# Will this change to a Trainium2 kernel pass its check?

The kernel runs 3 model parts in a row (starcoder3, gmlpb, pe) on the 8 cores of one Trainium2 chip. It is written with Tile and Bass and kept as a source tree under src/, which a build step joins into one file. The check builds it, runs it in the instruction-level simulator with the race detector on, and compares the outputs with a reference. The source before the change passes.

## The change

~~~diff
--- a/src/common/arena.py
+++ b/src/common/arena.py
@@ -8,8 +8,8 @@
     "mixed": 4,
     "beside": (5, 6, 7),
     "first_norm": (0, 1, 2, 3, 4),
-    "queries": (0, 1, 2, 3, 4, 5),
-    "rotation": (6, 7),
+    "queries": (2, 3, 4, 5, 6, 7),
+    "rotation": (0, 1),
     "turn_a": (1, 2, 3),
     "hidden": (0, 1, 2, 3, 4, 5),
     "sums_b": (6, 7),
--- a/src/common/attention.py
+++ b/src/common/attention.py
@@ -1,9 +1,9 @@
 from src.common.flip import flip
 from src.common.softmax import exponent, scale_rows
 class Tile:
-    def __init__(self, query, keys, masks, value, n, out, bank, last):
+    def __init__(self, query, keys, masks, value, n, out, bank, last, written=lambda: None):
         self.query, self.keys, self.masks, self.value, self.n = query, keys, masks, value, n
-        self.out, self.bank, self.last = out, bank, last
+        self.out, self.bank, self.last, self.written = out, bank, last, written
 class Attention:
     def __init__(self, k, scores, weights, turned, banks, small):
         self.k, self.scores, self.weights, self.turned, self.banks, self.small = k, scores, weights, turned, banks, small
@@ -13,6 +13,7 @@
         k, width, keys = self.k, 128 * tile.n, tile.keys()
         scores = k.bank(self.scores.take(k.PE))[:, 0:width]
         view = scores if len(keys.shape) == 2 else scores.rearrange("q (t c p) -> q t c p", c=8, p=16)
+        k.PE.wait(tile.written())
         last = k.pe.matmul(view, tile.query(), keys, start=True, stop=not tile.masks)
         for i, (at, mask) in enumerate(tile.masks):
             cols = scores[:, 128 * at : 128 * at + 128]
--- a/src/common/rope.py
+++ b/src/common/rope.py
@@ -7,7 +7,7 @@
         raw = k.mem[self.raws.take(k.ACT)][:, 0 : psum.shape[-1]]
         k.ACT.wait(ready)
         return raw, k.ACT.mark(k.act.activation(raw, psum, ACT.Identity, bias=bias, scale=scale))
-    def finish(self, out, raw, ready, cos, sin, view=lambda ap: ap):
+    def finish(self, out, raw, ready, cos, sin, view=lambda ap: ap, at=None):
         k, n = self.k, cos.shape[-1]
         bank = k.bank(self.banks.take(k.PE))[:, 0:n]
         k.PE.wait(ready)
@@ -21,6 +21,7 @@
         k.DVE.wait_own()
         self.banks.free(free)
         done = k.DVE.mark(k.dve.tensor_tensor(out, t1, t2, OP.add))
-        self.raws.free([turned, free], self.raws.at)
+        if at is not None:
+            self.raws.free([turned, free], at)
         return done
 
--- a/src/gmlpb/layer.py
+++ b/src/gmlpb/layer.py
@@ -20,13 +20,11 @@
 def block(k, b, x, meet, late):
     m = k.mem
     rows.stats(k, b, x)
-    k.rest.fill("gm_norm")
+    k.rest.fill(f"gm_norm{b}")
     rows.turn(k, b, x)
     meet.gather(m[f"gm_h{b}"][:], m["gm_h_own"][:], "R q b t -> S q b R t")
     rows.add_bias(k, b, x)
     k.rest.fill("gm_h")
-    if b == 0:
-        positions.constants(k, 1)
     features.gates(k, b)
     stats, all_ = m["gm_stats"][:].rearrange("p t s -> p (t s)"), m[f"gm_allstats{b}"][:]
     meet.gather(all_.rearrange("p c t s -> p c (t s)"), stats, "R p f -> S p R f")
@@ -34,7 +32,9 @@
     features.values(k, b)
     if b:
         enter.tables(k)
-    k.rest.fill("gm_stats")
+    else:
+        positions.constants(k, 1)
+    k.rest.fill(f"gm_stats{b}")
     features.normalize(k, b)
     features.mix(k, b)
     features.output(k, b)
--- a/src/pe/qkv.py
+++ b/src/pe/qkv.py
@@ -29,8 +29,7 @@
                 copied = k.ACT.mark(k.act.activation(value[:], psum, ACT.Identity, bias=k.vec("pe_b_v"), scale=1.0))
                 k.over(copied, 2)
         for name, raw, at, point in begun:
-            raws.at = at
-            rotation.finish(m[f"pe_{name}"][:], raw, point, cos, sin)
+            rotation.finish(m[f"pe_{name}"][:], raw, point, cos, sin, at=at)
         k.PE.wait(copied)
         view, turned = flip(k, 5, [value[:, P * i : P * i + P] for i in range(TILES)], m["ident"][:], P)
         k.ACT.wait(turned)
--- a/src/schedule.py
+++ b/src/schedule.py
@@ -15,7 +15,7 @@
     k.stream, k.side_stream = Stream(k, "sp", k.sp, 12), Stream(k, "act", k.act, 5)
     with k.tc.manual_schedule():
         program(k)
-GAPS = {"upA": 0, "low": 3, "gm_norm": 1, "gm_h": 3, "gm_stats": 2, "gm_parts": 2}
+GAPS = {"upA": 0, "low": 3, "gm_norm0": 2, "gm_norm1": 1, "gm_h": 3, "gm_stats0": 1, "gm_stats1": 2, "gm_parts": 2}
 GAPS |= {"pe_norm": 1, "pe_h": 5, "pe_qkv": 2, "pe_parts": 1, "pe_h2": 4}
 def program(k):
     k.rest = Rest(k, GAPS)
--- a/src/starcoder3/attend.py
+++ b/src/starcoder3/attend.py
@@ -4,10 +4,10 @@
 from src.common.parts import Parts
 from src.common.weave import run as run_woven
 from src.common.weave import weave
-from src.starcoder3.config import COLS, HEADS, P, TILES, WINDOW_TILES
+from src.starcoder3.config import A, B, COLS, HEADS, P, TILES, WINDOW_TILES
 OUT = BANKS["mixed"]
-def query_tile(k, t, head):
-    m, first = k.mem, max(0, t - WINDOW_TILES + 1)
+def query_tile(k, t, head, ready):
+    m, first, chunk = k.mem, max(0, t - WINDOW_TILES + 1), A if t < B.first else B
     n, bank = t - first + 1, OUT
     return Tile(
         query=lambda: m["sc_q"][:, head, P * t : P * t + P],
@@ -18,24 +18,26 @@
         out=lambda: k.bank(bank)[:, P * head : P * head + P],
         bank=bank,
         last=head == HEADS - 1,
+        written=lambda: [ready[head, chunk], ready["k", chunk]],
     )
 def project(k, parts, t, j, ready=None):
     m, cols = k.mem, slice(512 * j, 512 * j + 512)
     pairs = [(m["sc_mix"][:, h, P * t : P * t + P], m[f"sc_wo{h}"][:, cols]) for h in range(HEADS)]
     parts.group(f"sc_part{t}", m[f"sc_part{t}"][:, cols], pairs, ready)
 class Woven:
-    def __init__(self, k):
-        self.k, self.extra = k, []
+    def __init__(self, k, queries):
+        self.k, self.extra, self.queries = k, [], queries
         weights, turned = Ring([f"sc_p{i}" for i in range(3)]), Ring([f"sc_pT{i}" for i in range(3)])
         self.att = Attention(k, Ring(BANKS["scores"]), weights, turned, Ring(BANKS["turned"]), k.mem["small"])
+        queries.rotation.banks = self.att.banks
         self.banks = Ring(BANKS["beside"])
         self.parts = Parts(k, self.banks)
-        steps = [query_tile(k, t, head) for t in range(TILES) for head in range(HEADS)]
+        steps = [query_tile(k, t, head, queries.ready) for t in range(TILES) for head in range(HEADS)]
         self.it = weave(k, self.att, steps, HEADS, self.mixed_out, self.pieces)
     def pieces(self, i):
         late = i - HEADS - 2
         if late < 0:
-            return []
+            return self.queries.jobs(i, self.banks)
         t, first = late // HEADS, 2 * (late % HEADS)
         work = [lambda mixed, j=j: project(self.k, self.parts, t, j, mixed[t]) for j in (first, first + 1)]
         return work + [self.extra.pop(0) for _ in range(min(2, len(self.extra)))]
--- a/src/starcoder3/layer.py
+++ b/src/starcoder3/layer.py
@@ -14,7 +14,7 @@
 from src.starcoder3.config import A, B, COLS, LAST, TILES, UP_BLOCKS
 def first_loads(k):
     k.stream.send(loads.rows(k))
-    k.side_stream.send([loads.affine(k), loads.vectors(k), loads.rotation(k), loads.bias_kv(k)])
+    k.side_stream.send([loads.affine(k)])
     k.stream.send([load for g in range(4) for load in loads.w_kv(k, g)])
     k.stream.send([loads.w_q(k, g) for g in range(4)], max_dma_last_dim=768)
 def other_vectors(k):
@@ -28,6 +28,7 @@
         table(k, ACT.Exp)
         warm(k, 28, "start")
         ln1.affine(k)
+        k.side_stream.send([loads.bias_kv(k), loads.vectors(k), loads.rotation(k)])
         ln1.run(k)
         ln1.send(k, meet)
         kv.run(k)
@@ -40,10 +41,11 @@
     other_vectors(k)
     for c in (A, B):
         residual.add_bias(k, c, "b_o")
-    q.run(k)
+    k.queries = q.Queries(k)
+    k.queries.run()
     k.stream.send([loads.w_up(k, 3)])
 def attention(k):
-    m, woven = k.mem, attend.Woven(k)
+    m, woven = k.mem, attend.Woven(k, k.queries)
     outs = [m[f"sc_recv{t}"][:] for t in range(TILES)] + [m[f"sc_h2{c.name}{half}"][:] for c in (A, B) for half in range(2)]
     with meeting(k, outs) as meet:
         woven.run("sc_att0", 11)
--- a/src/starcoder3/ln1.py
+++ b/src/starcoder3/ln1.py
@@ -33,7 +33,7 @@
         k.ACT.mark(k.act.copy(out, view.rearrange("p j (i g) -> p i g j", g=PIECES)))
 def vectors(k):
     with section(k, "sc_vectors"):
-        turn_vectors(k, 0, 4, scaled=[("sc_b_q", SCALE)])
+        turn_vectors(k, 0, 5, scaled=[("sc_b_q", SCALE)])
 def send(k, meet):
     for g in range(len(GROUPS)):
         meet.gather_turned(k.mem[f"sc_h{g}"][:], k.mem[f"sc_h_own{g}"])
@@ -41,12 +41,12 @@
     m = k.mem
     with section(k, "sc_tables"):
         for i, name in enumerate(("sc_cos", "sc_sin")):
-            view = k.bank16(4 + i)[:, 0:TOKENS].rearrange("d (j p) -> d j p", p=P)
+            view = k.bank16(i)[:, 0:TOKENS].rearrange("d (j p) -> d j p", p=P)
             for half in range(2):
                 for j in range(TILES):
                     block = m["sc_rot_raw"][:, i, j, :]
                     turned = k.pe.transpose(view[64 * half : 64 * half + 64, j, :], block, m["ident"][:])
             k.ACT.wait(k.PE.mark(turned))
             out = m[name][:].rearrange("d (p j) -> d j p", p=P)
-            k.over(k.ACT.mark(k.act.copy(out, view)), name, 4 + i)
+            k.over(k.ACT.mark(k.act.copy(out, view)), name, i)
 
--- a/src/starcoder3/plan.py
+++ b/src/starcoder3/plan.py
@@ -23,7 +23,8 @@
     at("sc_n2A", [A.rows, WIDTH], BF16, RB, ("sc_collectA", "sc_collectA"))
     at("sc_n2B", [48, WIDTH], BF16, RB + SLOT, ("sc_collectA", "sc_upA"))
     for t in range(TILES):
-        at(f"sc_part{t}", [128, WIDTH], BF16, RB + SLOT * t, ("sc_att", "sc_att" if t < 2 else "sc_collectA"))
+        part = ("sc_collectA" if t == 4 else "sc_att", "sc_att" if t < 2 else "sc_collectA")
+        at(f"sc_part{t}", [128, WIDTH], BF16, RB + SLOT * t, part)
         at(f"sc_recv{t}", [128, WIDTH], BF16, RC + SLOT * t, ("sc_att", "sc_collectA"))
         at(f"sc_low_part{t}", [128, 512], BF16, RB + SLOT * t, ("sc_upB", "gm_0"))
         at(f"sc_low_recv{t}", [128, 512], BF16, RC + SLOT * t, ("sc_upA", "gm_0"))
@@ -59,7 +60,6 @@
     at("sc_v_dup", [ROWS, 8, 128], BF16, RC + 3 * SLOT, ("start", "sc_kv"))
     at("sc_rot_raw", [128, 2, TILES, 64], BF16, RC + 3 * SLOT + 2048, ("start", "sc_ln1"))
     at("vec_rows0", [128, 128], BF16, RC + 3 * SLOT + 4608, ("start", "sc_q"))
-    at("sc_k_raw", [128, 8, ROWS], BF16, RC + 4 * SLOT, ("start", "sc_q"))
 def attention(at, places):
     s = places["att"]
     at("sc_q", [128, HEADS, TOKENS], BF16, s, ("sc_q", "sc_att"))
@@ -68,10 +68,12 @@
     for i in range(3):
         at(f"sc_p{i}", [128, 512], BF16, s + 6400 + 1024 * i, ("sc_att", "sc_att"))
         at(f"sc_pT{i}", [128, 512], BF16, s + 9472 + 1024 * i, ("sc_att", "sc_att"))
-        at(f"sc_raw{i}", [128, 384], BF16, s + 6400 + 768 * i, ("sc_q", "sc_q"))
+    for i in range(3):
+        at(f"sc_raw{i}", [128, 384], BF16, RB + 4 * SLOT + 768 * i, ("sc_q", "sc_att"))
     for i in range(4):
-        at(f"sc_turn{i}", [128, 384], BF16, s + 8704 + 768 * i, ("sc_q", "sc_q"))
+        at(f"sc_turn{i}", [128, 384], BF16, RB + 4 * SLOT + 2304 + 768 * i, ("sc_q", "sc_att"))
+    at("sc_k_raw", [128, 8, ROWS], BF16, places["bias0"] + 1024, ("start", "sc_att"))
     at("sc_mix", [128, HEADS, TOKENS], BF16, places["mix"], ("sc_att", "sc_collectA"))
-    at("sc_cos", [128, TOKENS], BF16, places["h2own"], ("start", "sc_q"))
-    at("sc_sin", [128, TOKENS], BF16, places["h2own"] + 1280, ("start", "sc_q"))
+    at("sc_cos", [128, TOKENS], BF16, places["h2own"], ("start", "sc_att"))
+    at("sc_sin", [128, TOKENS], BF16, places["h2own"] + 1280, ("start", "sc_att"))
 
--- a/src/starcoder3/q.py
+++ b/src/starcoder3/q.py
@@ -2,41 +2,59 @@
 from src.common.order import Ring, section
 from src.common.rope import Rotation
 from src.common.rows import by_tile, natural
-from src.starcoder3.config import CHUNKS, GROUPS, HEADS, KT, LAST, P, SCALE
-def group(k, pair, g):
-    m, (head, c, bank) = k.mem, pair
-    out, first = by_tile(k.bank(bank)[:, 0 : c.size]), sum(GROUPS[:g])
+from src.starcoder3.config import A, B, CHUNKS, GROUPS, HEADS, KT, LAST, P, SCALE
+def bank_of(head, chunk):
+    return BANKS["queries"][head + HEADS * CHUNKS.index(chunk)]
+def group(k, head, c, g):
+    m = k.mem
+    out, first = by_tile(k.bank(bank_of(head, c))[:, 0 : c.size]), sum(GROUPS[:g])
     for i in range(GROUPS[g]):
         kt = first + i
         w = m[f"sc_wq{kt // 6}"][:, kt % 6, P * head : P * head + P]
         moving = natural(m[f"sc_h{g}"][:, :, i, :], c.first, c.n)
         product = k.pe.matmul(out, w, moving, start=kt == 0, stop=kt == KT - 1)
     return k.PE.mark(product)
-def run(k):
-    m = k.mem
-    with section(k, "sc_q"):
-        pairs = [(head, c, BANKS["queries"][2 * head + i]) for head in range(HEADS) for i, c in enumerate(CHUNKS)]
-        for g in range(LAST):
-            for pair in pairs:
-                group(k, pair, g)
-        raws, banks = Ring([f"sc_raw{i}" for i in range(3)]), Ring(BANKS["rotation"])
-        rotation = Rotation(k, "half_turn", raws, [f"sc_turn{i}" for i in range(4)], banks)
-        for c in CHUNKS:
-            raw, cols = natural(m["sc_k_raw"][:], c.first, c.n), c.cols
-            rotation.finish(m["sc_kT"][:, cols], raw, None, m["sc_cos"][:, cols], m["sc_sin"][:, cols], by_tile)
-        begun = None
-        for pair in pairs + [None]:
-            if pair:
-                head, c, bank = pair
-                ready, psum = group(k, pair, LAST), k.bank(bank)[:, 0 : c.size]
-            if begun:
-                (h, b), (raw, at, point) = begun
-                raws.at = at
-                out = m["sc_q"][:, h, b.cols]
-                rotation.finish(out, raw, point, m["sc_cos"][:, b.cols], m["sc_sin"][:, b.cols])
-            if pair:
-                raw, point = rotation.start(psum, ready, k.vec("sc_b_q", head), SCALE)
-                begun = (head, c), (raw, raws.at, point)
-                k.over(point, bank)
-        banks.over(k)
+class Queries:
+    def __init__(self, k):
+        self.k, self.raws, self.begun = k, Ring([f"sc_raw{i}" for i in range(3)]), []
+        self.rotation = Rotation(k, "half_turn", self.raws, [f"sc_turn{i}" for i in range(4)], Ring(BANKS["rotation"]))
+        self.ready = {}
+    def start(self, head, c):
+        k, ready = self.k, group(self.k, head, c, LAST)
+        psum = k.bank(bank_of(head, c))[:, 0 : c.size]
+        raw, point = self.rotation.start(psum, ready, k.vec("sc_b_q", head), SCALE)
+        self.begun.append((head, c, raw, self.raws.at, point))
+        return point
+    def finish(self):
+        m, (head, c, raw, at, point) = self.k.mem, self.begun.pop(0)
+        out, cos, sin = m["sc_q"][:, head, c.cols], m["sc_cos"][:, c.cols], m["sc_sin"][:, c.cols]
+        self.ready[head, c] = self.rotation.finish(out, raw, point, cos, sin, at=at)
+    def keys(self, c):
+        m = self.k.mem
+        raw, out, cos, sin = natural(m["sc_k_raw"][:], c.first, c.n), m["sc_kT"], m["sc_cos"], m["sc_sin"]
+        self.ready["k", c] = self.rotation.finish(out[:, c.cols], raw, None, cos[:, c.cols], sin[:, c.cols], by_tile)
+    def run(self):
+        k = self.k
+        with section(k, "sc_q"):
+            for g in range(LAST):
+                for c in CHUNKS:
+                    for head in range(HEADS):
+                        group(k, head, c, g)
+            for head in range(HEADS):
+                k.over(self.start(head, A), bank_of(head, A))
+                if head:
+                    self.finish()
+            self.keys(A)
+            self.finish()
+            self.rotation.banks.over(k)
+    def jobs(self, i, banks):
+        def start(mixed):
+            banks.free(self.start(i, B), at=i)
+        def finish(mixed):
+            self.finish()
+        def keys(mixed):
+            self.keys(B)
+        if i < HEADS:
+            return [start, finish] if i else [start]
+        return [finish, keys] if i == HEADS else []
 
~~~

## Review

The change moves query banks, the rotation, the raw tiles and several loads. Where does src/starcoder3/plan.py place each tile, and over which sections does each live?

~~~text
$ cat -n src/starcoder3/plan.py | sed -n '1,76p'
1	from src.common.kern import BF16, F32
2	from src.starcoder3.config import A, B, CHUNKS, COLS, GROUPS, HALF, HEADS, KT, P, PIECE, PIECES, ROWS, TILES, TOKENS, UP_BLOCKS, WIDTH
3	SLOT = 6144
4	RA, RB, RC, RD, RE, RF, S = 0, 31232, 61952, 92672, 129536, 147968, 166400
5	def place(k, s):
6	    at = k.mem.place
7	    weights(at)
8	    first_norm(at)
9	    for i, c in enumerate(CHUNKS):
10	        at(f"sc_x1{c.name}", [c.rows, WIDTH], BF16, s + 6144 * i, ("start", "end"))
11	    s += 12288
12	    at("sc_bias_kv", [1, 512], BF16, s, ("start", "sc_kv"))
13	    places = {"bias0": s, "att": s + 4096, "mix": s + 16640, "h2own": s + 20480, "end": s + 24320}
14	    attention(at, places)
15	    for h in range(2):
16	        at(f"sc_h2A_own{h}", [128, HALF, A.rows], BF16, places["bias0"] + 2048 + 768 * h, ("sc_collectA", "sc_upA"))
17	        own = places["end"] + 3200 if h else places["h2own"] + 2560
18	        at(f"sc_h2B_own{h}", [128, HALF, B.rows], BF16, own, ("sc_collectA", "sc_upA"))
19	        at(f"sc_h2A{h}", [128, 8, HALF, A.rows], BF16, RA + 6400 * h, ("sc_collectA", "sc_upA"))
20	        at(f"sc_h2B{h}", [128, 8, HALF, B.rows], BF16, RA + 12800 + 9216 * h, ("sc_collectA", "sc_upB"))
21	    at("sc_hidA", [128, UP_BLOCKS, 256], BF16, places["att"], ("sc_upA", "gm_1"))
22	    at("sc_hidB", [128, UP_BLOCKS, 384], BF16, places["att"] + 3072, ("sc_upA", "pe_in"))
23	    at("sc_n2A", [A.rows, WIDTH], BF16, RB, ("sc_collectA", "sc_collectA"))
24	    at("sc_n2B", [48, WIDTH], BF16, RB + SLOT, ("sc_collectA", "sc_upA"))
25	    for t in range(TILES):
26	        at(f"sc_part{t}", [128, WIDTH], BF16, RB + SLOT * t, ("sc_att", "sc_att" if t < 2 else "sc_collectA"))
27	        at(f"sc_recv{t}", [128, WIDTH], BF16, RC + SLOT * t, ("sc_att", "sc_collectA"))
28	        at(f"sc_low_part{t}", [128, 512], BF16, RB + SLOT * t, ("sc_upB", "gm_0"))
29	        at(f"sc_low_recv{t}", [128, 512], BF16, RC + SLOT * t, ("sc_upA", "gm_0"))
30	        at(f"sc_high_part{t}", [128, 512 * (COLS - 1)], BF16, RB + SLOT * t + 1024, ("gm_0", "pe_in"))
31	        at(f"sc_high_recv{t}", [128, 512 * (COLS - 1)], BF16, RD + 5120 * t, ("gm_0", "end"))
32	    at("sc_affine", [128, 4, KT], F32, places["end"] + 2560, ("start", "sc_upA"))
33	    at("vec_rows1", [128, 128], BF16, places["end"] + 2944, ("start", "sc_upA"))
34	    at("sc_affine_raw", [4 * PIECES, P * PIECE], BF16, RC + 4 * SLOT + 1280, ("start", "sc_ln1"))
35	    at("sc_y0", [ROWS, 512], BF16, places["end"], ("gm_0", "end"))
36	    return places
37	def weights(at):
38	    for g in range(4):
39	        at(f"sc_wk{g}", [128, 6, 256], BF16, RB + SLOT * g, ("start", "sc_kv"))
40	        at(f"sc_wv{g}", [128, 6, 256], BF16, RB + SLOT * g + 3072, ("start", "sc_kv"))
41	        at(f"sc_wq{g}", [128, 6, 384], BF16, RE + 4608 * g, ("start", "sc_q"))
42	        at(f"sc_wup{g}", [128, 6, 768], BF16, RD + 9216 * g, ("sc_att" if g == 3 else "start", "sc_upB"))
43	    for h in range(HEADS):
44	        at(f"sc_wo{h}", [128, WIDTH], BF16, RF + SLOT * h, ("start", "sc_collectA"))
45	    for b in range(UP_BLOCKS):
46	        base, first = (RE, "sc_att") if b < 3 else (RF, "sc_upA")
47	        at(f"sc_wdown{b}", [128, WIDTH], BF16, base + SLOT * (b % 3), (first, "gm_1"))
48	def first_norm(at):
49	    at("sc_x_0", [ROWS, WIDTH // 2], BF16, RC, ("start", "sc_ln1"))
50	    at("sc_x_1", [ROWS, WIDTH // 2], BF16, RB + 4 * SLOT, ("start", "sc_ln1"))
51	    at("sc_n", [ROWS, WIDTH], BF16, RC + SLOT, ("start", "sc_ln1"))
52	    own, slots = RC + 2 * SLOT, (RA, RA + 6400, RA + 12800, RA + 22016, RD + 27648)
53	    for g, n in enumerate(GROUPS):
54	        at(f"sc_h_own{g}", [128, n, ROWS], BF16, own, ("start", "sc_kv"))
55	        at(f"sc_h{g}", [128, 8, n, ROWS], BF16, slots[g], ("start", "sc_q"))
56	        own += 160 * n
57	    at("sc_k_rows", [ROWS, 256], BF16, RC + 2 * SLOT + 3840, ("start", "sc_kv"))
58	    at("sc_k_dup", [128, 8, ROWS], BF16, RC + 2 * SLOT + 4352, ("start", "sc_kv"))
59	    at("sc_v_dup", [ROWS, 8, 128], BF16, RC + 3 * SLOT, ("start", "sc_kv"))
60	    at("sc_rot_raw", [128, 2, TILES, 64], BF16, RC + 3 * SLOT + 2048, ("start", "sc_ln1"))
61	    at("vec_rows0", [128, 128], BF16, RC + 3 * SLOT + 4608, ("start", "sc_q"))
62	    at("sc_k_raw", [128, 8, ROWS], BF16, RC + 4 * SLOT, ("start", "sc_q"))
63	def attention(at, places):
64	    s = places["att"]
65	    at("sc_q", [128, HEADS, TOKENS], BF16, s, ("sc_q", "sc_att"))
66	    at("sc_kT", [128, TOKENS], BF16, s + 3840, ("sc_q", "sc_att"))
67	    at("sc_v", [128, TILES, 128], BF16, s + 5120, ("sc_kv", "sc_att"))
68	    for i in range(3):
69	        at(f"sc_p{i}", [128, 512], BF16, s + 6400 + 1024 * i, ("sc_att", "sc_att"))
70	        at(f"sc_pT{i}", [128, 512], BF16, s + 9472 + 1024 * i, ("sc_att", "sc_att"))
71	        at(f"sc_raw{i}", [128, 384], BF16, s + 6400 + 768 * i, ("sc_q", "sc_q"))
72	    for i in range(4):
73	        at(f"sc_turn{i}", [128, 384], BF16, s + 8704 + 768 * i, ("sc_q", "sc_q"))
74	    at("sc_mix", [128, HEADS, TOKENS], BF16, places["mix"], ("sc_att", "sc_collectA"))
75	    at("sc_cos", [128, TOKENS], BF16, places["h2own"], ("start", "sc_q"))
76	    at("sc_sin", [128, TOKENS], BF16, places["h2own"] + 1280, ("start", "sc_q"))
~~~

The plan lines gave places and lives: sc_h4 lies at RD + 27648 until sc_q, where sc_wup3 starts at sc_att, and sc_wq0 to sc_wq3 end at sc_q, while the changed jobs would run start in sc_att. How do the banks and the memory places in src/common/arena.py work, and how are lives enforced?

~~~text
$ cat -n src/common/arena.py | sed -n '1,42p'
1	import math
2	from concourse import mybir
3	from src.stages import WHEN
4	SLAB = 207 * 1024
5	BANKS = {
6	    "scores": (0, 1),
7	    "turned": (2, 3),
8	    "mixed": 4,
9	    "beside": (5, 6, 7),
10	    "first_norm": (0, 1, 2, 3, 4),
11	    "queries": (0, 1, 2, 3, 4, 5),
12	    "rotation": (6, 7),
13	    "turn_a": (1, 2, 3),
14	    "hidden": (0, 1, 2, 3, 4, 5),
15	    "sums_b": (6, 7),
16	    "turn_b": (0, 1, 6, 7),
17	    "low": (4, 5, 6),
18	    "rest": (6, 7),
19	}
20	class Placed:
21	    def __init__(self, name, handle, touch):
22	        self.name, self.handle, self.touch, self.shape = name, handle, touch, handle.shape
23	    def __getitem__(self, key):
24	        self.touch(self.name, self.handle)
25	        return self.handle[key]
26	class Arena:
27	    def __init__(self, nc, touch):
28	        self.nc, self.touch = nc, touch
29	        self.base = -(-nc.sbuf_base // 32) * 32
30	        nc.alloc_sbuf_tensor("arena", [128, SLAB], mybir.dt.uint8)
31	        self.placed, self.tensors = [], {}
32	    def place(self, name, shape, dtype, offset, life):
33	        size, life = math.prod(shape[1:]) * mybir.dt.size(dtype), (WHEN[life[0]], WHEN[life[1]])
34	        assert offset % 32 == 0 and offset + size <= SLAB, (name, offset, size)
35	        for other, at, length, lives in self.placed:
36	            apart = at + length <= offset or offset + size <= at or lives[1] < life[0] or life[1] < lives[0]
37	            assert apart, f"{name} {offset, size, life} meets {other} {at, length, lives}"
38	        self.placed.append((name, offset, size, life))
39	        handle = self.nc.alloc_sbuf_tensor_at(name, list(shape), dtype, offset=self.base + offset)
40	        self.tensors[name] = Placed(name, handle, self.touch)
41	    def __getitem__(self, name):
42	        return self.tensors[name]
~~~

arena.py showed that lives are compared only when placing. Open hazards: jobs in sc_att reading sc_h4 and sc_wq3 after their lives, and query banks held past sc_q. In what order does src/starcoder3/layer.py send sc_wup3?

~~~text
$ cat -n src/starcoder3/layer.py | sed -n '1,80p'
1	from src.common.arena import BANKS
2	from src.common.exchange import meeting
3	from src.common.order import Ring, section
4	from src.common.parts import Parts
5	from src.common.kern import ACT
6	from src.common.setup import table, warm
7	from src.gmlpb import layer as gm_layer
8	from src.gmlpb import loads as gm_loads
9	from src.gmlpb import positions as gm_positions
10	from src.gmlpb.config import BLOCKS as GM_BLOCKS
11	from src.gmlpb.config import OWN as GM_OWN
12	from src.pe import loads as pe_loads
13	from src.starcoder3 import attend, down, kv, ln1, loads, q, residual, up
14	from src.starcoder3.config import A, B, COLS, LAST, TILES, UP_BLOCKS
15	def first_loads(k):
16	    k.stream.send(loads.rows(k))
17	    k.side_stream.send([loads.affine(k), loads.vectors(k), loads.rotation(k), loads.bias_kv(k)])
18	    k.stream.send([load for g in range(4) for load in loads.w_kv(k, g)])
19	    k.stream.send([loads.w_q(k, g) for g in range(4)], max_dma_last_dim=768)
20	def other_vectors(k):
21	    name, dmas = k.vec.loads(1, gm_loads.vectors(k) + pe_loads.vectors(k))
22	    dmas += k.vec.own_loads(1, gm_loads.own_vectors(k), GM_BLOCKS, GM_OWN)
23	    k.stream.send([(name, dmas)] + gm_loads.biases(k))
24	def queries(k):
25	    m = k.mem
26	    outs = [m[f"sc_h{g}"][:] for g in range(LAST + 1)] + [m["sc_k_raw"][:], m["sc_v"][:]]
27	    with meeting(k, outs, refills=False) as meet:
28	        table(k, ACT.Exp)
29	        warm(k, 28, "start")
30	        ln1.affine(k)
31	        ln1.run(k)
32	        ln1.send(k, meet)
33	        kv.run(k)
34	        kv.send(k, meet)
35	        ln1.vectors(k)
36	        ln1.tables(k)
37	    k.stream.hold([f"sc_h{LAST}"])
38	    k.stream.send(loads.residual(k))
39	    k.stream.send([loads.w_o(k, h) for h in range(3)] + [loads.w_up(k, g) for g in range(3)])
40	    other_vectors(k)
41	    for c in (A, B):
42	        residual.add_bias(k, c, "b_o")
43	    q.run(k)
44	    k.stream.send([loads.w_up(k, 3)])
45	def attention(k):
46	    m, woven = k.mem, attend.Woven(k)
47	    outs = [m[f"sc_recv{t}"][:] for t in range(TILES)] + [m[f"sc_h2{c.name}{half}"][:] for c in (A, B) for half in range(2)]
48	    with meeting(k, outs) as meet:
49	        woven.run("sc_att0", 11)
50	        attend.send(k, meet, [0, 1])
51	        def sum_piece(mixed, j):
52	            residual.collect_piece(k, A, j, woven.banks)
53	        woven.run("sc_att1", 2)
54	        woven.extra = [lambda mixed, j=j: sum_piece(mixed, j) for j in range(COLS)]
55	        woven.parts.evacuate_by(("act",))
56	        woven.run("sc_att2", 1)
57	        attend.send(k, meet, [2])
58	        k.stream.hold(["sc_recv2"])
59	        k.stream.send([loads.w_down(k, b) for b in range(3)])
60	        woven.run("sc_att3", 2)
61	        residual.norm(k, A)
62	        woven.run("sc_att4", 1)
63	        parts = Parts(k, Ring(BANKS["rest"]), ("act",))
64	        def last_pieces(half):
65	            attend.project(k, parts, TILES - 1, half)
66	            parts.banks.over(k)
67	        residual.turn_and_send(k, A, meet, BANKS["turn_a"], last_pieces)
68	        with section(k, "sc_att5"):
69	            for j in range(2, COLS):
70	                attend.project(k, parts, TILES - 1, j)
71	            parts.banks.over(k)
72	        attend.send(k, meet, range(3, TILES))
73	        residual.add_bias(k, A, "b_down")
74	        gm_layer.vectors(k)
75	        up.blocks(k, A, 0)
76	        sum_b(k)
77	        up.blocks(k, A, 1, range(3))
78	        residual.turn_and_send(k, B, meet, BANKS["turn_b"])
79	        up.blocks(k, A, 1, range(3, UP_BLOCKS))
80	        residual.add_bias(k, B, "b_down")
~~~

layer.py line 44 sends sc_wup3 before woven.run at line 49. What are GROUPS, LAST, KT and the chunks A and B in src/starcoder3/config.py, which fix the group that start reads?

~~~text
$ cat -n src/starcoder3/config.py | sed -n '1,29p'
1	P = 128
2	TOKENS, WIDTH, HIDDEN, CORES = 640, 3072, 6144, 8
3	HEADS, DIM = 3, 128
4	SCALE = 0.088388348
5	KT = WIDTH // P
6	TILES, WINDOW_TILES = 5, 4
7	UP_BLOCKS = HIDDEN // CORES // P
8	PIECE = 6
9	PIECES = KT // PIECE
10	GROUPS = (5, 5, 5, 5, 4)
11	LAST = len(GROUPS) - 1
12	HALF = KT // 2
13	COLS = WIDTH // 512
14	ROWS = 16 * TILES
15	class Chunk:
16	    def __init__(self, name, first, n):
17	        self.name, self.first, self.n = name, first, n
18	        self.size, self.rows = P * n, 16 * n
19	        self.tiles = range(first, first + n)
20	        self.cols = slice(P * first, P * first + self.size)
21	        self.at = slice(first, first + n)
22	A, B = Chunk("A", 0, 2), Chunk("B", 2, 3)
23	CHUNKS = (A, B)
24	def piece(rows, g):
25	    return rows[:, P * PIECE * g : P * PIECE * (g + 1)]
26	def block(rows, b):
27	    return piece(rows, b // PIECE).rearrange("r (p j) -> r j p", j=PIECE)[:, b % PIECE, :]
28	def group_of(groups):
29	    return [(g, i) for g, n in enumerate(groups) for i in range(n)]
~~~

config.py gave LAST = 4, so start for chunk B reads sc_h4. How does src/common/weave.py call the pieces, and in which order with the attention steps?

~~~text
$ cat -n src/common/weave.py | sed -n '1,33p'
1	from src.common.order import section
2	def weave(k, att, steps, heads, mixed_out, pieces, act_turns=lambda i: i % 3 == 2):
3	    mixed, n = {}, len(steps)
4	    for i in range(n + 2):
5	        work = list(pieces(i))
6	        for following in ([steps[0]] if i == 0 else []) + steps[i + 1 : i + 2]:
7	            att.begin(following)
8	        if i < n:
9	            att.middle(steps[i])
10	        for piece in work[: len(work) // 2]:
11	            piece(mixed)
12	        if 0 < i <= n:
13	            att.turn(steps[i - 1], act_turns(i))
14	        for piece in work[len(work) // 2 :]:
15	            piece(mixed)
16	        if i > 1:
17	            before = steps[i - 2]
18	            done = att.product(before)
19	            if before.last:
20	                u = (i - 2) // heads
21	                out, psum = mixed_out(u)
22	                k.ACT.wait(done)
23	                mixed[u] = att.out_credit[before.bank] = k.ACT.mark(k.act.copy(out, psum))
24	        yield i
25	    return mixed
26	def run(k, name, att, banks, iterations, it, mix):
27	    with section(k, name):
28	        for _ in range(iterations):
29	            next(it)
30	        att.over()
31	        banks.over(k)
32	        ends = [(line, line.count, k.section_id) for line in (k.PE, k.ACT) if line.count]
33	        k.over(ends, mix, *(bank for bank in att.outs if bank in k.touched))
~~~

weave.py showed that step 6 begins at i = 5. How do Woven, mixed_out and run in src/starcoder3/attend.py use and free banks?

~~~text
$ cat -n src/starcoder3/attend.py | sed -n '1,50p'
1	from src.common.arena import BANKS
2	from src.common.attention import Attention, Tile
3	from src.common.order import Ring
4	from src.common.parts import Parts
5	from src.common.weave import run as run_woven
6	from src.common.weave import weave
7	from src.starcoder3.config import COLS, HEADS, P, TILES, WINDOW_TILES
8	OUT = BANKS["mixed"]
9	def query_tile(k, t, head):
10	    m, first = k.mem, max(0, t - WINDOW_TILES + 1)
11	    n, bank = t - first + 1, OUT
12	    return Tile(
13	        query=lambda: m["sc_q"][:, head, P * t : P * t + P],
14	        keys=lambda: m["sc_kT"][:, P * first : P * t + P],
15	        masks=[(n - 1, "causal")] + ([(0, "window")] if n == WINDOW_TILES else []),
16	        value=lambda j: m["sc_v"][:, first + j, :],
17	        n=n,
18	        out=lambda: k.bank(bank)[:, P * head : P * head + P],
19	        bank=bank,
20	        last=head == HEADS - 1,
21	    )
22	def project(k, parts, t, j, ready=None):
23	    m, cols = k.mem, slice(512 * j, 512 * j + 512)
24	    pairs = [(m["sc_mix"][:, h, P * t : P * t + P], m[f"sc_wo{h}"][:, cols]) for h in range(HEADS)]
25	    parts.group(f"sc_part{t}", m[f"sc_part{t}"][:, cols], pairs, ready)
26	class Woven:
27	    def __init__(self, k):
28	        self.k, self.extra = k, []
29	        weights, turned = Ring([f"sc_p{i}" for i in range(3)]), Ring([f"sc_pT{i}" for i in range(3)])
30	        self.att = Attention(k, Ring(BANKS["scores"]), weights, turned, Ring(BANKS["turned"]), k.mem["small"])
31	        self.banks = Ring(BANKS["beside"])
32	        self.parts = Parts(k, self.banks)
33	        steps = [query_tile(k, t, head) for t in range(TILES) for head in range(HEADS)]
34	        self.it = weave(k, self.att, steps, HEADS, self.mixed_out, self.pieces)
35	    def pieces(self, i):
36	        late = i - HEADS - 2
37	        if late < 0:
38	            return []
39	        t, first = late // HEADS, 2 * (late % HEADS)
40	        work = [lambda mixed, j=j: project(self.k, self.parts, t, j, mixed[t]) for j in (first, first + 1)]
41	        return work + [self.extra.pop(0) for _ in range(min(2, len(self.extra)))]
42	    def mixed_out(self, t):
43	        psum = self.k.bank(OUT)[:, 0 : P * HEADS].rearrange("q (h t) -> q h t", h=HEADS)
44	        return self.k.mem["sc_mix"][:, :, P * t : P * t + P], psum
45	    def run(self, name, iterations):
46	        run_woven(self.k, name, self.att, self.banks, iterations, self.it, "sc_mix")
47	def send(k, meet, tiles):
48	    for t in tiles:
49	        meet.scatter_rows(k.mem[f"sc_recv{t}"][:], k.mem[f"sc_part{t}"][:])
50	assert COLS == 6
~~~

In attend.py projects start at i = 5. The sc_h4 read stays open: layer.py line 44 sends sc_wup3 before sc_att0. Does send in src/common/stream.py issue a load at once, or can it lie in a queue past sc_att0?

~~~text
$ cat -n src/common/stream.py | sed -n '1,22p'
1	class Stream:
2	    def __init__(self, k, name, engine, depth):
3	        self.k, self.name, self.engine, self.turn = k, name, engine, 0
4	        self.held = k.tc.alloc_semaphore(f"{name}_held")
5	        self.ring = [k.tc.alloc_semaphore(f"{name}{i}") for i in range(depth)]
6	    def hold(self, names):
7	        done = {}
8	        with self.k.tc.tile_critical(name=f"{self.name}_hold{self.turn}", done=done):
9	            tensors = [self.k.mem[x][:] for x in names]
10	            self.engine.keepalive_nop([self.engine.lower_ap(x) for x in tensors])
11	            self.engine.nop().then_inc(self.held, 1)
12	            done[(self.held, 1)] = tensors
13	    def send(self, loads, **how):
14	        assert len(loads) <= len(self.ring)
15	        done = {}
16	        with self.k.tc.tile_critical(name=f"{self.name}_{self.turn}", done=done):
17	            for name, dmas, *sources in loads:
18	                sem = self.ring[self.turn % len(self.ring)]
19	                self.turn += 1
20	                for out, in_ in dmas:
21	                    self.engine.dma_start(out=out, in_=in_, **how).then_inc(sem, 16)
22	                done[(sem, 16 * len(dmas))] = [self.k.mem[x][:] for x in (name, *sources)]
~~~

stream.py showed that send issues its loads in program order inside a critical block, so sc_wup3 stands between sc_q and sc_att0. Which tile and which bytes does w_up write for g = 3 in src/starcoder3/loads.py?

~~~text
$ cat -n src/starcoder3/loads.py | sed -n '1,40p'
1	from src.common.rows import own_rows, own_tile
2	from src.starcoder3.config import A, B, P, PIECE, PIECES, WIDTH
3	def piece(dram, g):
4	    return dram[P * PIECE * g : P * PIECE * (g + 1), :].rearrange("(p j) f -> p j f", p=P)
5	def whole(k, name, source):
6	    return name, [(k.mem[name][:], source)]
7	def rows(k):
8	    half, x = WIDTH // 2, k.ins["starcoder3_x"]
9	    return [(f"sc_x_{i}", [(k.mem[f"sc_x_{i}"][:], own_rows(k, x, slice(half * i, half * i + half)))]) for i in range(2)]
10	def vectors(k):
11	    names = ("b_q", "b_up")
12	    return k.vec.loads(0, [("sc_" + name, "starcoder3_" + name) for name in names])
13	def affine(k):
14	    out, pairs = k.mem["sc_affine_raw"], []
15	    for i, name in enumerate(("g_a", "b_a", "g_m", "b_m")):
16	        row = k.ins["starcoder3_" + name].rearrange("(g c) -> g c", g=PIECES)
17	        pairs.append((out[PIECES * i : PIECES * (i + 1), :], row))
18	    return "sc_affine_raw", pairs
19	def rotation(k):
20	    out = k.mem["sc_rot_raw"]
21	    return "sc_rot_raw", [(out[:, i], k.ins["starcoder3_" + n].rearrange("(p i) d -> p i d", p=P)) for i, n in enumerate(("cos", "sin"))]
22	def bias_kv(k):
23	    out = k.mem["sc_bias_kv"]
24	    return "sc_bias_kv", [(out[:, 256 * i : 256 * i + 256], k.ins["starcoder3_" + n][:].unsqueeze(0)) for i, n in enumerate(("b_k", "b_v"))]
25	def w_kv(k, g):
26	    return [whole(k, f"sc_w{n}{g}", piece(k.ins["starcoder3_w_" + n], g)) for n in "kv"]
27	def w_q(k, g):
28	    return whole(k, f"sc_wq{g}", piece(k.ins["starcoder3_w_q"], g))
29	def w_up(k, g):
30	    return whole(k, f"sc_wup{g}", piece(k.ins["starcoder3_w_up"], g))
31	def w_o(k, h):
32	    return whole(k, f"sc_wo{h}", k.ins["starcoder3_w_o"][P * h : P * h + P, :])
33	def w_down(k, b):
34	    return whole(k, f"sc_wdown{b}", k.ins["starcoder3_w_down"][P * b : P * b + P, :])
35	def residual(k):
36	    out, x = [], k.ins["starcoder3_x"]
37	    for c in (A, B):
38	        x1 = k.mem[f"sc_x1{c.name}"]
39	        out.append((f"sc_x1{c.name}", [(x1[16 * n : 16 * n + 16, :], own_tile(k, x, t)) for n, t in enumerate(c.tiles)]))
40	    return out
~~~

loads.py fills the tile whole. Which lines in docs say how Tile orders accesses of overlapping tensors, and what it does when a tensor is read after another was written over it?

~~~text
$ grep -rnE 'overlap|alias|alloc_sbuf_tensor_at|uninit|stale|overwritten' docs
(library or docs, not printed)
~~~

The docs grep pointed to 02-tile.md line 154 on aliases. How does Tile order a read of sc_h4 after sc_wup3 was written?

~~~text
$ cat -n docs/trainium-docs/programming-models/02-tile.md | sed -n '140,170p'
(library or docs, not printed)
~~~

The 02-tile.md lines say of sections with done= that Tile takes tensors which alloc_sbuf_tensor_at put on common bytes under different names as aliases, and that, in the code around a body and where that code meets the body, it orders their accesses as it would overlapping accesses to a single tensor. The sc_wup3 send stands first in the program, so the sc_h4 read in sc_att0 would likely wait for it. Which lib lines define a check of reads by tensor, or call such memory invalid or overwritten?

~~~text
$ grep -rnE '(read|Read)[a-z ]{0,40}(overwritten|by another|other tensor|different (tensor|allocation)|wrong tensor|belongs|freed|invalidated|reused|uninitialized)|[Ss]hadow[ _-]?[Mm]em|(tensor|alloc)_id.*(read|mismatch)' lib/concourse
(library or docs, not printed)
~~~

The grep pointed to bass_interp_rust.pyi lines 444 to 446 for the ShadowMemory that the simulator holds for SBUF and PSUM. What does that class record for each byte, and does it check the tensor of a read, which would decide a bad read against wrong values for sc_h4?

~~~text
$ cat -n lib/concourse/bass_interp_rust.pyi | sed -n '435,512p'
(library or docs, not printed)
~~~

The pyi lines 443 to 465 describe a last-writer record for each byte, where, unless check_uninitialized_reads is switched off (it is on by default), a read of unwritten bytes or of another tensor's bytes raises, so the sc_h4 read after the sc_wup3 load would count as a bad read. Does the check on the changed kernel stop on that read in sc_att0?

## Verdict

1. Change: q.Queries.run keeps the last group of chunk A in sc_q; jobs, called from Woven.pieces, run the last group of chunk B at i = 0 to 2 in sc_att0.
2. Main hazard: LAST = 4 (config.py 10-11), so start reads sc_h4 at RD + 27648 (plan.py 52-55). sc_wup3 starts at RD + 9216 * 3 = RD + 27648 (plan.py 42). Before, q.run finished every group before layer.py 44 sent sc_wup3. The change keeps that send after queries.run and before woven.run("sc_att0", 11). stream.py 13-22 issues it there, loads.py 5-6 and 29-30 fill the whole tile. Arena compares declared lives, not uses (arena.py 32-37), so placing does not object. The load stands before the read in the program, so the read likely finds the bytes of sc_wup3. The simulator's last-writer record, with its read check on as by default, raises on that.
3. sc_wq3 holds: the loads over RE come after sc_att2 (layer.py 56-59).
4. Banks: chunk B uses 5, 6, 7, freed through the beside ring before projects start at i = 5 (attend.py 35-38).
5. Score reads of chunk B in sc_att0 wait on written(); chunk B is finished at i = 3, and step 6 begins at i = 5.
6. Open, weighed low: lives in gmlpb/plan.py and pe/plan.py, and turn_vectors, were not read.

Forecast: bad read.

## The check

~~~text
tile_stack_starcoder3_gmlpb_pe.py: 50 modules, 1889 lines
E   concourse.bass_interp.WorkerFailure: Worker process crashed during simulation: 1 (exit code 1), 2 (exit code 1), 3 (exit code 1), 4 (exit code 1), 5 (exit code 1), 6 (exit code 1), 7 (exit code 1)
E   Worker 1 raised RuntimeError: Attempt to read data for sbuf tensor timed_kernel/sc_h4_146 (id: 57) accessed memory that's potentially conflicting with
E     - timed_kernel/sc_wup3_124 (debug: Some(OpDebugInfo(OpDebugInfoData { op_name: None, tensorizer_id: None, filename: Some("tile_stack_starcoder3_gmlpb_pe.py"), lineno: Some(46), bass_funcname: Some("common_arena__Arena.place"), kernel_name: Some("test_tile_stack_starcoder3_gmlpb_pe:timed_kernel"), 
E    [len(self.mem_ids) = 233]
E   caused by RuntimeError: in instruction I-960: OpDebugInfo(OpDebugInfoData { op_name: None, tensorizer_id: None, filename: Some("tile_stack_starcoder3_gmlpb_pe.py"), lineno: Some(116), bass_funcname: Some("common_kern__Engine.__getattr__.<locals>.call"), kernel_name: Some("test_tile_stack_starcoder3_gmlpb_pe:timed_kernel"), 
E   (The other workers' errors are in this exception's `raised`, and on stderr.)
1 failed
~~~

## Finding the cause

The check confirmed the bad read: a read of sc_h4 met bytes of sc_wup3, and Worker 1 raised in instruction I-960. The build and all placements went through before it. Does moving the sc_wup3 load behind the section sc_att0 let every read find the bytes of sc_h4, and does anything else in the change then fail?

The message names a read of sc_h4 that met bytes of sc_wup3. Both start at RD + 27648 (plan.py: slot 4 of first_norm, and RD + 9216 * 3 in weights). The changed Queries.run multiplies group LAST = 4 for chunk A alone in sc_q, and Queries.jobs runs it for chunk B at i = 0, 1 and 2, which lie in the 11 iterations of sc_att0. The unchanged line in layer.queries still sends w_up(k, 3) after queries.run and before sc_att0. In the program the load thus stands after the chunk A reads and before the chunk B reads of sc_h4, which fits the message. The change that set it off is pieces returning self.queries.jobs(i, self.banks) without moving that send.

~~~diff
--- a/src/starcoder3/layer.py
+++ b/src/starcoder3/layer.py
@@ -43,12 +43,12 @@
         residual.add_bias(k, c, "b_o")
     k.queries = q.Queries(k)
     k.queries.run()
-    k.stream.send([loads.w_up(k, 3)])
 def attention(k):
     m, woven = k.mem, attend.Woven(k, k.queries)
     outs = [m[f"sc_recv{t}"][:] for t in range(TILES)] + [m[f"sc_h2{c.name}{half}"][:] for c in (A, B) for half in range(2)]
     with meeting(k, outs) as meet:
         woven.run("sc_att0", 11)
+        k.stream.send([loads.w_up(k, 3)])
         attend.send(k, meet, [0, 1])
         def sum_piece(mixed, j):
             residual.collect_piece(k, A, j, woven.banks)
~~~

The check will likely pass. The sc_wup3 load then waits for the sc_att0 reads of sc_h4, no other stream load moves past it, and chunk B stays woven into the attention as the change intended. A second fault elsewhere in the change remains possible, since the run stopped early.

~~~text
tile_stack_starcoder3_gmlpb_pe.py: 50 modules, 1889 lines
Relative error of output 0 in the simulator: 5.286e-03
Relative error of output 1 in the simulator: 7.846e-03
Relative error of output 2 in the simulator: 8.315e-03
1 passed
~~~

The fix was run again with one part left out at a time (lines of the changed kernel):
- src/starcoder3/layer.py:46: needed; without it: E   concourse.bass_interp.WorkerFailure: Worker process crashed during simulation: 1 (exit code 1), 2 (exit code 1), 3 (exit code 1), 4 (exit code 1), 5 (exit code 1), 6 (exit code 1), 7 (exit code 1)
- src/starcoder3/layer.py:52: needed; without it: E   concourse.bass_interp.WorkerFailure: Worker process crashed during simulation: 1 (exit code 1), 2 (exit code 1), 3 (exit code 1), 4 (exit code 1), 5 (exit code 1), 6 (exit code 1), 7 (exit code 1)

## Why

In src/starcoder3/plan.py, sc_h4 and sc_wup3 both start at RD + 27648. The change to src/starcoder3/q.py leaves the last query group of chunk B to Queries.jobs, in sc_att0, while src/starcoder3/layer.py still sent w_up(k, 3) before that section. The load therefore replaced sc_h4 before chunk B read it, and the check stopped on a read of sc_h4 that conflicted with sc_wup3; the message names no chunk. Moving that one send behind woven.run("sc_att0", 11) made the check pass. With either half of the move left out, workers crashed again; the printed line does not name the tiles. In the source before the change and in the version that passed, the sc_wup3 load stood after the last section that reads sc_h4; in the change as first checked, it stood before that section.

Read before the verdict: src/starcoder3/plan.py:1-76, src/common/arena.py:1-42, src/starcoder3/layer.py:1-80, src/starcoder3/config.py:1-29, src/common/weave.py:1-33, src/starcoder3/attend.py:1-50, src/common/stream.py:1-22, src/starcoder3/loads.py:1-40, docs/trainium-docs/programming-models/02-tile.md:140-170, lib/concourse/bass_interp_rust.pyi:435-512.
